# Will this change to a Trainium2 kernel pass its check?

The kernel runs 3 model parts in a row (bertl, olmo1, exaone) on the 8 cores of one Trainium2 chip. It is written with Tile and Bass and kept as a source tree under src/, which a build step joins into one file. The check builds it, runs it in the instruction-level simulator with the race detector on, and compares the outputs with a reference. The source before the change passes.

## The change

~~~diff
--- a/src/schedule.py
+++ b/src/schedule.py
@@ -28,6 +28,7 @@
 from src.olmo1.config import SLICES
 STAGES = ["start", "q0", "q1", "a1", "u0", "d0", "u1", "d1", "qa", "qb", "ab", "ga", "da", "gb0", "gb1", "gb2", "gb3", "db", "tail"]
 RINGS = {"mm": [0, 1, 2], "up": [0, 1, 2, 5], "ln": [3, 5], "pv": [5], "sc": [3, 4], "tp": [6, 7], "l3": [5, 6, 7], "sums": [3, 4, 6, 7]}
+WARM = "warm"
 SEMS = 18
 IN_ORDER = {ENG.PE, ENG.Activation, ENG.DVE, ENG.Pool, ENG.SP}
 def plan():
@@ -56,7 +57,12 @@
     yield from e_load.down_weights(cx)
 def run_order(cx, stages):
     for s in stages:
-        lead(cx.loads, s) if isinstance(s, int) else lead(s, 1)
+        if s is WARM:
+            warm(cx, 2)
+        elif isinstance(s, int):
+            lead(cx.loads, s)
+        else:
+            lead(s, 1)
 def first_layer(cx):
     scalar, vector = cx.nc.scalar.copy, cx.nc.vector.tensor_copy
     act.want(cx, act.EXP)
@@ -93,7 +99,9 @@
     norm0, project1, norm1 = b_oproj.finish(cx, 0), b_oproj.project(cx, 1), b_oproj.finish(cx, 1)
     lead(norm0, 1)
     cx.enter("u0")
-    drain(project1, norm0)
+    drain(project1)
+    warm(cx, 4, "sc")
+    drain(norm0)
     lead(norm1, 1)
     cx.stream.hold(cx.live["b_x1", 0])
     o_load.qkv_weights(cx, "lo")
@@ -105,7 +113,7 @@
     fold = o_load.fold_qkv_weights(cx)
     scalar(cx.new("o_vec")[:], cx.t["o_vec16"][:])
     drain(b_oproj.residual(cx, 0))
-    warm(cx, 4, "sc")
+    warm(cx, 6, "sc")
     up0 = b_ffn.up(cx, 0)
     drain(up0)
     cx.enter("d0")
@@ -146,11 +154,11 @@
     qkv1, norm0 = o_entry.qkv(cx, 1), o_norm.run(cx, 0)
     a123, g0 = o_attention.run(cx, (1, 2, 3)), o_ffn.gate(cx, 0, ["ab", "ga", "ga", "ga"])
     run_order(cx, [qkv1, 1, qkv1, qkv1, 1, qkv1, qkv1, 1, qkv1, qkv1, a123, 1])
-    run_order(cx, [qkv1, norm0, a123, norm0, qkv1, 1, a123, qkv1, qkv1, 1])
+    run_order(cx, [qkv1, norm0, a123, norm0, qkv1, 1, WARM, a123, WARM, qkv1, qkv1, 1])
     drain(norm0, qkv1)
     lead(cx.loads, 2)
     cx.enter("ab")
-    run_order(cx, [a123, a123, 1, a123, 1, a123, 1, g0, a123, a123, g0, a123])
+    run_order(cx, [WARM, a123, WARM, a123, 1, WARM, a123, 1, a123, 1, g0, a123, a123, g0, a123])
     drain(a123)
     run_order(cx, [g0, g0])
     cx.enter("ga")
~~~

## Review

The change adds warm calls in new places of the schedule: one with count 4 and the ring "sc", others with count 2 and the default ring. It also raises an existing "sc" call from 4 to 6. The question: where is warm defined, and which lines of src/ call it?

~~~text
$ grep -rnE '\bwarm\b|WARM|"warm' src
src/schedule.py:12:from src.common.matmul import warm
src/schedule.py:63:    warm(cx, 7)
src/schedule.py:101:    warm(cx, 6, "sc")
src/schedule.py:108:    warm(cx, 4, "sc")
src/schedule.py:142:        warm(cx, 2)
src/common/consts.py:15:        bf("warm", (512,), first, last),
src/common/matmul.py:21:def warm(cx, n, role="mm"):
src/common/matmul.py:22:    if "warm" not in cx.t:
src/common/matmul.py:23:        cx.nc.vector.memset(cx.new("warm")[:], 0.0)
src/common/matmul.py:24:    zero, bank = cx.t["warm"], cx.bank(role, [P, 512])
~~~

The function warm is defined at src/common/matmul.py line 21, takes a bank from cx.bank(role, [P, 512]), and is called at schedule.py lines 63, 101, 108 and 142. The question: what instructions does it issue?

~~~text
$ cat -n src/common/matmul.py | sed -n '1,70p'
1	from src.common.dims import BF16, P
2	from src.common.order import arrived
3	def accumulate(cx, out, pairs, first=True, last=True, section=False):
4	    end = len(pairs) - 1
5	    for i, (lhsT, rhs) in enumerate(pairs):
6	        cx.last_pe = ins = cx.nc.tensor.matmul(out, lhsT, rhs, start=first and i == 0, stop=last and i == end)
7	        section or arrived(cx, ins)
8	    return ins
9	def side_by_side(cx, role, rows, chunks, banks=1):
10	    stride = 32 if rows <= 32 else 64
11	    outs = []
12	    while len(outs) < chunks:
13	        group = [cx.bank(role, [P, 512]) for _ in range(banks)]
14	        outs += [group[i % banks][at : at + rows, :] for i, at in enumerate(range(0, P, stride))]
15	    return outs[:chunks]
16	def accumulate_chunks(cx, outs, steps):
17	    for i, (lhsT, rhs) in enumerate(steps):
18	        for n, out in enumerate(outs):
19	            cx.last_pe = cx.nc.tensor.matmul(out, lhsT, rhs(n), start=i == 0, stop=i == len(steps) - 1)
20	            arrived(cx, cx.last_pe)
21	def warm(cx, n, role="mm"):
22	    if "warm" not in cx.t:
23	        cx.nc.vector.memset(cx.new("warm")[:], 0.0)
24	    zero, bank = cx.t["warm"], cx.bank(role, [P, 512])
25	    for i in range(n):
26	        cx.nc.tensor.matmul(bank[:], zero[:, :P], zero[:], start=i == 0, stop=i == n - 1)
27	def flip(cx, src, blocks, tokens, evacuate, group=8):
28	    per = min(blocks, 1024 // tokens, group)
29	    view = src.rearrange("t (p k) -> t k p", k=blocks)
30	    for k0 in range(0, blocks, per):
31	        n = min(per, blocks - k0)
32	        bank = cx.bank("tp", [P, per, tokens], dtype=BF16)
33	        for i in range(n):
34	            cx.nc.tensor.transpose(bank[:, i, :], view[:, k0 + i, :], cx.t["ident"][:tokens, :tokens])
35	        evacuate(bank[:, :n, :], k0, n)
~~~

The grep placed the schedule's warm calls at schedule.py lines 63 to 142. The question: what are plan and the stages?

~~~text
$ cat -n src/schedule.py | sed -n '1,80p'
1	from contextlib import ExitStack
2	from src.bertl import attention as b_attention
3	from src.bertl import ffn as b_ffn
4	from src.bertl import finish as b_finish
5	from src.bertl import load as b_load
6	from src.bertl import oproj as b_oproj
7	from src.bertl import plan as b_plan
8	from src.bertl import qkv as b_qkv
9	from src.common import act, consts, exchange, home, inbox
10	from src.common.context import Ctx
11	from src.common.dims import BF16, CORES, ENG
12	from src.common.matmul import warm
13	from src.common.order import drain, lead, some, weave
14	from src.exaone import attention as e_attention
15	from src.exaone import ffn as e_ffn
16	from src.exaone import keys as e_keys
17	from src.exaone import load as e_load
18	from src.exaone import oproj as e_oproj
19	from src.exaone import plan as e_plan
20	from src.exaone import qkv as e_qkv
21	from src.olmo1 import attention as o_attention
22	from src.olmo1 import entry as o_entry
23	from src.olmo1 import ffn as o_ffn
24	from src.olmo1 import finish as o_finish
25	from src.olmo1 import load as o_load
26	from src.olmo1 import norm as o_norm
27	from src.olmo1 import plan as o_plan
28	from src.olmo1.config import SLICES
29	STAGES = ["start", "q0", "q1", "a1", "u0", "d0", "u1", "d1", "qa", "qb", "ab", "ga", "da", "gb0", "gb1", "gb2", "gb3", "db", "tail"]
30	RINGS = {"mm": [0, 1, 2], "up": [0, 1, 2, 5], "ln": [3, 5], "pv": [5], "sc": [3, 4], "tp": [6, 7], "l3": [5, 6, 7], "sums": [3, 4, 6, 7]}
31	SEMS = 18
32	IN_ORDER = {ENG.PE, ENG.Activation, ENG.DVE, ENG.Pool, ENG.SP}
33	def plan():
34	    return inbox.plan("start", "tail") + consts.plan("start", "tail") + b_plan.buffers() + o_plan.buffers() + e_plan.buffers()
35	def run(tc, ins, outs):
36	    with ExitStack() as stack:
37	        cx = Ctx(tc, ins, outs, stack, plan(), STAGES, RINGS)
38	        cx.y0 = [tc.nc.dram_tensor(f"y0_{s}", [CORES, 48, 1024], BF16) for s in range(2)]
39	        cx.y1 = tc.nc.dram_tensor("y1_0", [CORES, 16, 2048], BF16)
40	        drams = [d[:, :, :] for d in [*cx.y0, cx.y1]]
41	        stack.enter_context(exchange.opened(cx, inbox.SIZES, drams, SEMS))
42	        stack.enter_context(tc.manual_schedule(engines=IN_ORDER))
43	        both_last(cx, second_layer(cx, first_layer(cx)))
44	def loads(cx):
45	    yield from o_load.tables(cx)
46	    yield from e_load.past(cx, "k")
47	    yield from o_load.o_weights(cx)
48	    for s in range(SLICES):
49	        yield from o_load.gate_weights(cx, s)
50	    yield from o_load.down_weights(cx)
51	    yield from e_load.qkv_weights(cx)
52	    yield from e_load.past(cx, "v")
53	    yield from e_load.o_weights(cx)
54	    for n in ("gate", "up"):
55	        yield from e_load.gate_weights(cx, n)
56	    yield from e_load.down_weights(cx)
57	def run_order(cx, stages):
58	    for s in stages:
59	        lead(cx.loads, s) if isinstance(s, int) else lead(s, 1)
60	def first_layer(cx):
61	    scalar, vector = cx.nc.scalar.copy, cx.nc.vector.tensor_copy
62	    act.want(cx, act.EXP)
63	    warm(cx, 7)
64	    consts.build(cx)
65	    cx.loads = loads(cx)
66	    b_load.first(cx)
67	    b_load.o_weights(cx)
68	    b_load.up_weights(cx)
69	    o_load.vectors(cx, cx.nc.sync)
70	    e_load.vectors(cx, cx.nc.sync)
71	    b_wdown = b_load.down_weights(cx)
72	    lead(b_wdown, 1)
73	    cx.core = cx.nc.gpsimd.partition_id()
74	    b_load.residuals(cx, 0)
75	    b_load.residuals(cx, 1)
76	    consts.build_mine(cx)
77	    o_load.constants(cx)
78	    cx.enter("q0")
79	    qkv0 = b_qkv.run(cx, 0)
80	    lead(qkv0, 3)
~~~

The lines of the stages with new warm calls have not been printed in full. The question: what stands before and after each insertion point from line 81 to line 160 of schedule.py?

~~~text
$ cat -n src/schedule.py | sed -n '81,160p'
81	    b_load.vectors(cx, "qvec", vector)
82	    drain(qkv0)
83	    cx.enter("q1")
84	    mixes, qkv1 = b_attention.run(cx), b_qkv.run(cx, 1)
85	    for pieces in (2, 1, 1, 2, 1, 1):
86	        lead(mixes, 1)
87	        lead(qkv1, pieces)
88	    drain(qkv1, mixes)
89	    cx.stream.hold(cx.live["b_mix", 1])
90	    drain(b_wdown)
91	    b_load.vectors(cx, "fvec", scalar)
92	    drain(b_oproj.project(cx, 0))
93	    norm0, project1, norm1 = b_oproj.finish(cx, 0), b_oproj.project(cx, 1), b_oproj.finish(cx, 1)
94	    lead(norm0, 1)
95	    cx.enter("u0")
96	    drain(project1, norm0)
97	    lead(norm1, 1)
98	    cx.stream.hold(cx.live["b_x1", 0])
99	    o_load.qkv_weights(cx, "lo")
100	    o_load.qkv_weights(cx, "hi")
101	    warm(cx, 6, "sc")
102	    drain(norm1)
103	    e_load.tables(cx)
104	    e_load.constants(cx)
105	    fold = o_load.fold_qkv_weights(cx)
106	    scalar(cx.new("o_vec")[:], cx.t["o_vec16"][:])
107	    drain(b_oproj.residual(cx, 0))
108	    warm(cx, 4, "sc")
109	    up0 = b_ffn.up(cx, 0)
110	    drain(up0)
111	    cx.enter("d0")
112	    down0 = b_ffn.down(cx, 0, ("dve", "act"))
113	    cx.stream.hold(cx.live["b_x1", 1])
114	    lead(cx.loads, 6)
115	    drain(b_oproj.residual(cx, 1), down0, some(fold, 3))
116	    cx.enter("u1")
117	    up1 = b_ffn.up(cx, 1)
118	    run_order(cx, [up1, up1, fold, up1, fold, up1, fold])
119	    drain(up1)
120	    act.want(cx, act.EXP)
121	    return fold
122	def second_layer(cx, fold):
123	    f0, n0 = b_finish.run(cx, 0), o_entry.norm(cx, 0)
124	    cx.enter("d1")
125	    d1 = b_ffn.down(cx, 1, ("act", "act"))
126	    cx.stream.hold(cx.live["b_sums", 0])
127	    run_order(cx, [f0, 4, d1, f0, d1, d1, n0])
128	    keys = e_keys.turn(cx, "ddaaaaaa")
129	    drain(d1, n0, fold, o_load.turn_tables(cx))
130	    lead(keys, 2)
131	    cx.stream.hold(cx.live["o_n", 0])
132	    lead(cx.loads, 4)
133	    cx.enter("qa")
134	    qkv0 = o_entry.qkv(cx, 0)
135	    f1, n1 = b_finish.run(cx, 1), o_entry.norm(cx, 1)
136	    run_order(cx, [f1, f1, *[qkv0] * 3, keys, *[qkv0] * 3, keys, n1, *[qkv0] * 3, keys, *[qkv0] * 3, keys])
137	    drain(n1, qkv0, keys)
138	    cx.enter("qb")
139	    a0 = o_attention.run(cx, (0,))
140	    for _ in range(4):
141	        lead(a0, 1)
142	        warm(cx, 2)
143	    drain(a0)
144	    cx.stream.hold(cx.live["o_n", 1])
145	    lead(cx.loads, 2)
146	    qkv1, norm0 = o_entry.qkv(cx, 1), o_norm.run(cx, 0)
147	    a123, g0 = o_attention.run(cx, (1, 2, 3)), o_ffn.gate(cx, 0, ["ab", "ga", "ga", "ga"])
148	    run_order(cx, [qkv1, 1, qkv1, qkv1, 1, qkv1, qkv1, 1, qkv1, qkv1, a123, 1])
149	    run_order(cx, [qkv1, norm0, a123, norm0, qkv1, 1, a123, qkv1, qkv1, 1])
150	    drain(norm0, qkv1)
151	    lead(cx.loads, 2)
152	    cx.enter("ab")
153	    run_order(cx, [a123, a123, 1, a123, 1, a123, 1, g0, a123, a123, g0, a123])
154	    drain(a123)
155	    run_order(cx, [g0, g0])
156	    cx.enter("ga")
157	    n1 = o_norm.run(cx, 1)
158	    run_order(cx, [g0, 1, g0] * 4 + [n1, n1, g0, n1])
159	    drain(g0)
160	    return n1
~~~

warm takes one bank per call. Hazards opened: a bank of "mm" or "sc" taken while a suspended piece still holds it; PE order blocking on an unissued release. The question: where does cx.bank lead?

~~~text
$ cat -n src/common/context.py | sed -n '1,80p'
1	from src.common.arena import Arena
2	from src.common.pipe import Pipe
3	from src.common.stream import Stream
4	class Tiles(dict):
5	    def __init__(self, arena):
6	        self.arena = arena
7	    def __getitem__(self, name):
8	        if name in self.arena.plan:
9	            self.arena.alive(name)
10	        return super().__getitem__(name)
11	class Ctx:
12	    def __init__(self, tc, ins, outs, stack, bufs, stages, rings):
13	        whole = lambda h: h[(slice(None),) * len(h.shape)]
14	        self.tc, self.nc = tc, tc.nc
15	        self.ins, self.outs = {k: whole(v) for k, v in ins.items()}, [whole(o) for o in outs]
16	        self.arena = Arena(tc, stack, bufs, stages, rings)
17	        self.t, self.live = Tiles(self.arena), {}
18	        self.stream, self.pipe, self.last_pe = Stream(self), Pipe(self), None
19	    def new(self, name):
20	        self.t[name] = self.arena.new(name)
21	        return self.t[name]
22	    def bank(self, role, shape, **kw):
23	        return self.arena.bank(role, shape, **kw)
24	    def enter(self, stage):
25	        self.arena.enter(stage)
~~~

The stages "qb" and "ab" get warm calls around pieces of a123. The question: which banks does the attention of olmo1 take, by which role, and which of them are held across its yields?

~~~text
$ cat -n src/olmo1/attention.py | sed -n '1,80p'
1	from src.common import softmax
2	from src.common.dims import P
3	from src.common.matmul import accumulate
4	from src.common.order import pipeline
5	from src.olmo1.config import E, HEADS
6	from src.olmo1.plan import part_in
7	def run(cx, tiles):
8	    nc, t, live, sums = cx.nc, cx.t, {}, cx.ex.set()
9	    def score(i, h):
10	        live[i, h] = scores = cx.bank("sc", [P, (i + 1) * P])
11	        at = slice(i * P, (i + 1) * P)
12	        nc.tensor.matmul(scores[:], t["o_qT"][:, h, at], t["o_kT"][:, h, : at.stop], start=True, stop=False)
13	        nc.tensor.matmul(scores[:, at], t["ident"][:], t["o_mask"][:], start=False, stop=True)
14	    def exp(i, h):
15	        raw, col = cx.arena.slot("o_raw_p"), cx.arena.slot("o_col")
16	        softmax.exp(cx, live[i, h][:], raw[:, : (i + 1) * P], col)
17	        live[i, h] = raw, col
18	    def divide(i, h):
19	        prob, (raw, col) = cx.arena.slot("o_p"), live[i, h]
20	        softmax.divide(cx, prob[:, : (i + 1) * P], raw[:, : (i + 1) * P], col)
21	        live[i, h] = prob
22	    def turn(i, h):
23	        probT = cx.arena.slot("o_pT")
24	        softmax.turn(cx, live[i, h], probT[:, : i + 1, :], i + 1, (nc.vector.tensor_copy, nc.scalar.copy)[h])
25	        live[i, h] = probT
26	    def mixing(i, h):
27	        bank = cx.bank("pv", [P, P])
28	        accumulate(cx, bank[:], [(t["o_v"][:, k, h * E : (h + 1) * E], live[i, h][:, k, :]) for k in range(i + 1)])
29	        if h == 0:
30	            live[i] = cx.arena.slot("o_mix")
31	        nc.vector.tensor_copy(live[i][:, h, :], bank[:])
32	    def output(i, h):
33	        if h == HEADS - 1:
34	            project(cx, i, live[i], sums)
35	            if i == tiles[-1]:
36	                sums.close()
37	    units = [(i, h) for h in range(HEADS) for i in tiles]
38	    yield from pipeline(units, (0, score), (0, exp), (1, divide), (2, turn), (3, mixing), (4, output))
39	def project(cx, j, mix, sums):
40	    for n in range(4):
41	        part = cx.arena.slot("o_part")
42	        at = slice(n * 512, (n + 1) * 512)
43	        weights = [cx.t[f"o_wo.{h}"] for h in range(HEADS)]
44	        pairs = [(mix[:, h, :], w[:, at]) for h, w in enumerate(weights)]
45	        cx.pipe.copy("project", ("act", "dve", "act", "act")[n], cx.bank("mm", [P, 512]), pairs, part[:], [mix, *weights], part)
46	        sums.scatter(part_in(cx, j)[:, at], part[:], "R (S i) n -> S (R i) n")
~~~

The piece qkv1 comes from src/olmo1/entry.py. The question: does a suspended qkv1 hold a bank of the ring "mm" when the two warm calls of line 149 take one?

~~~text
$ cat -n src/olmo1/entry.py | sed -n '1,80p'
1	from src.common.dims import ALU, CORES, OWN, P
2	from src.common.matmul import accumulate, flip
3	from src.common.norms import Layer
4	from src.common.softmax import turn
5	from src.olmo1.config import E, EPS, GROUPS, HEADS, KHALF, SCALE, own, span
6	from src.olmo1.plan import NORMED, NORMED_PARTS, ROWS, normed_block, normed_in
7	def norm(cx, g):
8	    nc, x = cx.nc, cx.t[f"b_y0.{g}"]
9	    norm = Layer(cx, f"o_n1.{g}")
10	    for i in range(2):
11	        norm.feed(x[:, i * 512 : (i + 1) * 512])
12	    norm.close(EPS)
13	    n, nT = cx.new(f"o_n.{g}"), cx.new(f"o_nT.{g}")
14	    norm.norm(n[:], x[:])
15	    yield
16	    per, batches = KHALF // NORMED_PARTS[g], []
17	    def out(bank, k0, c):
18	        nc.vector.tensor_copy(nT[:, k0 : k0 + c, :], bank[:, :, ROWS - own(g) :])
19	        batches.append((normed_in(cx, g, k0 // per), nT[:, k0 : k0 + c, :]))
20	    flip(cx, n, KHALF, ROWS, out, group=per)
21	    cx.live["o_n", g] = cx.ex.spread(*batches) if g else cx.ex.gather(*batches[0], "R p k t -> S p R k t")
22	    yield
23	def by_sender(ap):
24	    return ap.rearrange("p (j r i) -> p r j i", r=CORES, i=OWN)
25	def gathered(ap):
26	    return ap.rearrange("p (r j i) -> p r j i", r=CORES, i=OWN)
27	def qkv(cx, g):
28	    nc, t, at = cx.nc, cx.t, span(g)
29	    if g == 0:
30	        for n in ("o_qT", "o_kT", "o_v"):
31	            cx.new(n)
32	    width = at.stop - at.start
33	    late = []
34	    for h in range(HEADS):
35	        banks = [cx.bank("mm", [P, width]) for _ in "qkv"]
36	        for half in range(2):
37	            for part, (n, scale) in enumerate((("o_qT", SCALE), ("o_kT", 1.0), ("o_v", 1.0))):
38	                cols = slice((part * HEADS + h) * E, (part * HEADS + h + 1) * E)
39	                blocks = range(half * KHALF // 2, (half + 1) * KHALF // 2)
40	                pairs = [(t["o_wqkv"][:, k, cols], normed_block(cx, g, k)) for k in blocks]
41	                if half:
42	                    raw = cx.arena.slot("o_raw")
43	                    evacuate = lambda bank: nc.scalar.mul(by_sender(raw[:, :width]), gathered(bank), scale)
44	                    operands = [t["o_wqkv"], t[NORMED[g]]]
45	                    cx.pipe.run("qkv", "act", banks[part], pairs, evacuate, operands, [raw], first=False)
46	                    late.append((n, raw[:, :width], h))
47	                else:
48	                    accumulate(cx, banks[part][:], pairs, last=False)
49	                yield
50	                if len(late) > (2, 1)[g] or late and not half:
51	                    place(cx, g, *late.pop(0))
52	    for one in late:
53	        place(cx, g, *one)
54	    yield
55	def place(cx, g, n, raw, h):
56	    t, at = cx.t, span(g)
57	    if n == "o_v":
58	        tiles = slice(GROUPS[g][0], GROUPS[g][-1] + 1)
59	        turn(cx, raw, t[n][:, tiles, h * E : (h + 1) * E], len(GROUPS[g]), cx.nc.scalar.copy)
60	    else:
61	        rotate(cx, raw, t[n][:, h, at], at)
62	def rotate(cx, raw, dst, at):
63	    v, t = cx.nc.vector, cx.t
64	    width = at.stop - at.start
65	    turned, scaled = (cx.arena.slot(n)[:, :width] for n in ("o_turn", "o_scaled"))
66	    swapped = cx.bank("sc", [P, width])
67	    cx.nc.tensor.matmul(swapped[:], t["o_swap"][:], raw, start=True, stop=True)
68	    v.tensor_tensor(scaled, raw, t["o_cos"][:, at], ALU.mult)
69	    v.tensor_tensor(turned, swapped[:], t["o_sin"][:, at], ALU.mult)
70	    v.tensor_tensor(dst, scaled, turned, ALU.add)
~~~

In entry.py line 35 qkv takes three banks of "mm" per head and keeps them over yields into half 1; RINGS lists three for "mm". With line 149 the warm calls stand after the ninth lead of qkv1. The number of yields of qkv1 in entry.py lines 34 to 49 follows from HEADS, the two halves and q, k and v. The question: what value does HEADS have in the configuration of olmo1?

~~~text
$ grep -rnE . src/olmo1/config.py
1:from src.common.dims import ALL, CORES, OWN, P
2:T, D, F = 512, 2048, 8192
3:TILES = T // P
4:GROUPS = ((0,), (1, 2, 3))
5:HEADS = 2
6:E = 128
7:SCALE = 0.088388348
8:EPS = 1e-6
9:KD = D // P
10:KHALF = KD // 2
11:HALF = D // 2
12:KF = F // CORES // P
13:SLICES = 4
14:QKV = 3 * HEADS * E
15:SPEC = {
16:    "olmo1_w_q": (None, ALL), "olmo1_w_k": (None, ALL), "olmo1_w_v": (None, ALL), "olmo1_w_o": (ALL, None),
17:    "olmo1_w_gate": (None, ALL), "olmo1_w_up": (None, ALL), "olmo1_w_down": (ALL, None),
18:}
19:def own(g):
20:    return len(GROUPS[g]) * OWN
21:def span(g):
22:    return slice(GROUPS[g][0] * P, (GROUPS[g][-1] + 1) * P)
~~~

HEADS is 2, so the ninth lead of qkv1 ends half 0 of head 1 with its three "mm" banks holding open sums; half 1 resumes them with first=False from the tenth lead. The question: how does arena.bank pick the next bank, and with what tile call does it hand it out?

~~~text
$ cat -n src/common/arena.py | sed -n '72,110p'
72	    def bank(self, role, shape, dtype=F32):
73	        ring = self.rings[role]
74	        at = ring[self.turn[role] % len(ring)]
75	        self.turn[role] += 1
76	        self.count += 1
77	        size = 4 if dtype == F32 else 2
78	        for d in shape[1:]:
79	            size *= d
80	        assert size <= BANK_BYTES, shape
81	        return self.psum.tile(shape, dtype, offset=at * BANK_BYTES, name=f"{role}{self.count}")
82	def ring(make, name, slots, *rest):
83	    return [make(f"{name}.{i}", *rest) for i in range(slots)]
84	def bf(name, free, first, last, parts=P):
85	    return Buf(name, free, BF16, first, last, parts)
86	def f32(name, free, first, last, parts=P):
87	    return Buf(name, free, F32, first, last, parts)
~~~

The arena passes an explicit offset to tile. The question: which lines of docs speak of tile release, of offset, of overlap and of a deadlock in Tile?

~~~text
$ grep -rnE 'release|offset=|overlap|deadlock' docs
(library or docs, not printed)
~~~

arena.bank gives tiles by offset alone at line 81, and the ring turns on. Tile offsets are described in docs/trainium-docs/programming-models/02-tile.md at line 48. The question: what follows when the older of two overlapping tiles is used after the newer one is written?

~~~text
$ cat -n docs/trainium-docs/programming-models/02-tile.md | sed -n '24,90p'
(library or docs, not printed)
~~~

In 02-tile.md, line 48 says a tile's first write waits for the last use of earlier tiles written on its bytes. The question: what does Tile do when written order and a data wait contradict each other on one engine?

~~~text
$ cat -n docs/trainium-docs/programming-models/02-tile.md | sed -n '182,225p'
(library or docs, not printed)
~~~

02-tile.md line 206 says of the order written in a manual_schedule region: if the pool slot for which an instruction waits is freed only by a later instruction of the same engine, the compile ends in a deadlock. In qkv1 the open banks at the changed line 149 may be that case. The question for the check: does the build stop there?

## Verdict

1. The change adds warm(cx, 4, "sc") in "u0", raises line 108 to 6 matmuls, and adds default-role "mm" warms in "qb" and "ab".
2. Heaviest risk: entry.py line 35 takes three "mm" banks per head, and RINGS gives "mm" three offsets. Each half yields three times (HEADS = 2), so leads 1 to 6 are head 0. Line 148 leads qkv1 7 times; the changed line 149 twice more before WARM. At 7 + 2 = 9, half 0 of head 1 is written in q, k and v, and half 1 is not.
3. The first WARM takes the q bank's offset (arena.py lines 74 and 81). a123 has had one lead in line 148 and two in the changed line 149 by the second WARM, so its project (lag 4, attention.py lines 38 and 45) has not moved the ring. The second WARM takes the k bank's.
4. Now warm's first PE matmul waits for the last use of q's tile (02-tile.md line 48), which is the half 1 sum and its scalar evacuation, written at lead 10. PE is in IN_ORDER (schedule.py lines 32 and 42), so the wait blocks its own release: line 206 names this a deadlock.
5. "ab": line 150 drained qkv1, and project fills and copies each bank in one step (attention.py line 45); closed.
6. Result: the build stops.

Forecast: deadlock.

## The check

~~~text
tile_stack_bertl_olmo1_exaone.py: 41 modules, 1833 lines
E   concourse.bass_interp.DeadlockException: Deadlock detected!
E   Tile mm119_9038 (needed by I-9039, InstMatmult from src/common/matmul.py:26) is waiting for a slot of tag 'offset=0 bytes=2048 bufs=1 align_bytes=32' of pool 'banks' (bufs=1); all of that tag's slots are held by mm111_8961.
E   If the tiles on a line above must be live at the same time, raise bufs= for their tag or give some of them another tag.
E   If tiles on the same bytes must be live at the same time, give one of them other bytes, for example with offset= or a larger ring window.
Core 0 deadlocked waiting for tile slot mm119_9038 (space=PSUM, bytes=262144, tag=Some("offset=0 bytes=2048 bufs=1 align_bytes=32_banks_98")) in I-9039
(cores stuck: [0]; every core's waits and its program are in check.log)
1 failed
~~~

## Finding the cause

The build stopped on tile mm119_9038, needed by a matmul of warm at matmul.py line 26, at offset 0 held by mm111_8961. The question: what does check.log show of these two tiles and of schedule.py?

~~~text
$ grep -rnE 'mm11[1-9]_|mm12[0-9]_|schedule.py:[0-9]+' check.log
54915:Core 0, ins I-19129, BassTilePoolBoundary (release boundary of pool banks) from src/schedule.py:37 deadlocked waiting for instruction I-9858, InstTensorTensor from src/olmo1/norm.py:35 to complete in instruction I-19129
54916:Core 0, ins I-19129, BassTilePoolBoundary (release boundary of pool banks) from src/schedule.py:37 deadlocked waiting for instruction I-15748, InstMatmult from src/exaone/attention.py:48 to complete in instruction I-19129
54917:Core 0, ins I-19129, BassTilePoolBoundary (release boundary of pool banks) from src/schedule.py:37 deadlocked waiting for instruction I-15698, InstMatmult from src/common/matmul.py:6 to complete in instruction I-19129
54918:Core 0, ins I-19129, BassTilePoolBoundary (release boundary of pool banks) from src/schedule.py:37 deadlocked waiting for instruction I-16579, InstMatmult from src/exaone/ffn.py:13 to complete in instruction I-19129
54919:Core 0, ins I-19129, BassTilePoolBoundary (release boundary of pool banks) from src/schedule.py:37 deadlocked waiting for instruction I-9204, InstMatmult from src/common/matmul.py:26 to complete in instruction I-19129
54920:Core 0, ins I-19129, BassTilePoolBoundary (release boundary of pool banks) from src/schedule.py:37 deadlocked waiting for instruction I-15371, InstMatmult from src/exaone/attention.py:15 to complete in instruction I-19129
54921:Core 0, ins I-19129, BassTilePoolBoundary (release boundary of pool banks) from src/schedule.py:37 deadlocked waiting for instruction I-15044, InstMatmult from src/exaone/qkv.py:19 to complete in instruction I-19129
54922:Core 0, ins I-19129, BassTilePoolBoundary (release boundary of pool banks) from src/schedule.py:37 deadlocked waiting for instruction I-15321, InstMatmult from src/exaone/attention.py:15 to complete in instruction I-19129
54923:Core 0, ins I-19129, BassTilePoolBoundary (release boundary of pool banks) from src/schedule.py:37 deadlocked waiting for instruction I-20003, InstRemoteWaitInc from src/common/pipe.py:11 to complete in instruction I-19129
54924:Core 0, ins I-19129, BassTilePoolBoundary (release boundary of pool banks) from src/schedule.py:37 deadlocked waiting for instruction I-9104, InstTensorTensor from src/olmo1/norm.py:35 to complete in instruction I-19129
54925:Core 0, ins I-19129, BassTilePoolBoundary (release boundary of pool banks) from src/schedule.py:37 deadlocked waiting for instruction I-16479, InstMatmult from src/exaone/sums.py:38 to complete in instruction I-19129
54926:Core 0, ins I-19129, BassTilePoolBoundary (release boundary of pool banks) from src/schedule.py:37 deadlocked waiting for instruction I-9381, InstRemoteWaitInc from src/common/pipe.py:11 to complete in instruction I-19129
54927:Core 0, ins I-19129, BassTilePoolBoundary (release boundary of pool banks) from src/schedule.py:37 deadlocked waiting for instruction I-19122, InstMatmult from src/exaone/ffn.py:37 to complete in instruction I-19129
[cut]
~~~

A patch may move the warm of run_order to the ring "sc", whose scores are made in attention.py line 10 and read through softmax.exp in the same step. The question: does softmax.py keep a bank of "sc" in use beyond exp?

~~~text
$ cat -n src/common/softmax.py | sed -n '1,30p'
1	from src.common.act import activation
2	from src.common.dims import ACT, ALU, AX, BF16, P
3	def exp(cx, scores, prob, col):
4	    cx.nc.vector.tensor_reduce(col[:, 0:1], scores, AX.X, ALU.max, negate=True)
5	    activation(cx, prob, scores, ACT.Exp, bias=col[:, 0:1], accum_out=col[:, 1:2])
6	def divide(cx, out, prob, col):
7	    v = cx.nc.vector
8	    v.reciprocal(col[:, 2:3], col[:, 1:2])
9	    v.tensor_scalar(out, prob, col[:, 2:3], None, ALU.mult)
10	def turn(cx, prob, dst, blocks, copy):
11	    bank = cx.bank("tp", [P, blocks, P], dtype=BF16)
12	    for b in range(blocks):
13	        cx.nc.tensor.transpose(bank[:, b, :], prob[:, b * P : (b + 1) * P], cx.t["ident"][:])
14	    copy(dst, bank[:])
~~~

The roles "ln" and "sums" of RINGS share offset 3 with "sc", and f1 of line 136 comes from src/bertl/finish.py. The question: does f1 end its "ln" banks within its two leads of line 136?

~~~text
$ cat -n src/bertl/finish.py | sed -n '1,50p'
1	from src.bertl.config import EPS, HALF, MINE, SEGMENTS, TILES
2	from src.bertl.plan import part_in
3	from src.common import home
4	from src.common.consts import fold_mates
5	from src.common.dims import CORES, OWN
6	from src.common.matmul import accumulate_chunks, side_by_side
7	from src.common.norms import Layer
8	def run(cx, s):
9	    t = cx.t
10	    norm, banks = Layer(cx, f"b_n2.{s}"), side_by_side(cx, "ln", MINE, 2)
11	    halves = [slice(n * HALF, (n + 1) * HALF) for n in range(2)]
12	    steps = [(t["resid"][:], lambda n: t[f"b_x1.{s}"][:, halves[n]])]
13	    steps += [(w, lambda n, sums=sums: sums[:, halves[n]]) for w, sums in zip(fold_mates(cx), part_in(cx, s))]
14	    accumulate_chunks(cx, banks, steps)
15	    for bank in banks:
16	        norm.feed(bank)
17	    yield
18	    norm.close(EPS)
19	    z, y0 = cx.new(f"b_z.{s}"), cx.new(f"b_y0.{s}")
20	    for at, bank in zip(halves, banks):
21	        norm.centre(z[:, at], bank, t["b_gm"][:, at])
22	    for at in halves:
23	        norm.scale(y0[:, at], z[:, at], t["b_bm"][:, at])
24	    yield
25	def output(cx):
26	    batch = lambda s: (lambda r: [(cx.y0[s][r, :, :], cx.t[f"b_y0.{s}"][:])], cx.y0[s][:, :, :], True)
27	    home.send(cx, *[batch(s) for s in range(SEGMENTS)])
28	def store(cx, s):
29	    out = cx.outs[0].rearrange("(s j r i) n -> s j r i n", s=2, r=CORES, i=OWN)
30	    for j in range(TILES):
31	        cx.nc.sync.dma_start(out=out[s, j], in_=cx.y0[s][:, OWN * j : OWN * (j + 1), :])
~~~

The line numbers in schedule.py have moved with the change, and the patch needs whole lines of run_order. The question: what are the exact lines around the call warm(cx, 2) of run_order?

~~~text
$ cat -n src/schedule.py | sed -n '56,68p'
56	        yield from e_load.gate_weights(cx, n)
57	    yield from e_load.down_weights(cx)
58	def run_order(cx, stages):
59	    for s in stages:
60	        if s is WARM:
61	            warm(cx, 2)
62	        elif isinstance(s, int):
63	            lead(cx.loads, s)
64	        else:
65	            lead(s, 1)
66	def first_layer(cx):
67	    scalar, vector = cx.nc.scalar.copy, cx.nc.vector.tensor_copy
68	    act.want(cx, act.EXP)
~~~

In bertl/finish.py the banks have their last use before the second yield, which line 136 reaches, and softmax.exp reads its scores in the same step. More "sc" calls shift that ring's turn. The question: which lines of exaone take a bank, and of what role?

~~~text
$ grep -rnE 'bank\(|side_by_side\(' src/exaone
src/exaone/sums.py:16:    bank = cx.bank("l3", [P, QUARTER])
src/exaone/sums.py:35:    bank = cx.bank("l3", [P, KD, B])
src/exaone/sums.py:46:    ms = cx.bank("l3", [P, B])
src/exaone/attention.py:10:    banks = [cx.bank("sc", [P, B, HALF, G]) for _ in range(2)]
src/exaone/attention.py:35:    sums = cx.bank("l3", [P, BG])
src/exaone/attention.py:38:    out = cx.bank("l3", [P, B // 2, G])
src/exaone/attention.py:68:    turned = cx.bank("l3", [BG, P], dtype=m16.dtype)
src/exaone/attention.py:73:    bank = cx.bank("l3", [B, G])
src/exaone/ffn.py:10:        bank, part = cx.bank("l3", [P, KF * P]), cx.new(f"e_sum{n}")
src/exaone/ffn.py:17:    bank = cx.bank("l3", [P, 2, KF, B])
src/exaone/ffn.py:35:        bank = cx.bank("l3", [B, per, KD])
src/exaone/qkv.py:15:    tiles, sums = cx.bank("l3", [P, QKV]), cx.new("e_qkv4")
src/exaone/qkv.py:22:    bank = cx.bank("l3", [B, QKV])
src/exaone/qkv.py:45:    bank = cx.bank("l3", [P, G, B], dtype=BF16)
src/exaone/keys.py:7:        bank = cx.bank("tp", [P, 2 * per, P], dtype=BF16)
~~~

The grep covered src/exaone alone, and src/olmo1/finish.py has not been printed. The question: does it take a bank of "sc", and is that bank kept across a yield, so that a shifted turn could matter?

~~~text
$ cat -n src/olmo1/finish.py | sed -n '1,50p'
1	from src.common import home
2	from src.common.consts import PAD
3	from src.common.dims import ALU, CORES, OWN, P
4	from src.common.order import arrived
5	from src.olmo1.plan import part_in, y1_in
6	STRIDE = 32
7	AT = [(slice(n * STRIDE, n * STRIDE + OWN), slice(n * 512, (n + 1) * 512)) for n in range(4)]
8	def rows(cx):
9	    out = cx.new("o_rows")
10	    cx.nc.gpsimd.memset(out[:], 0.0)
11	    for here, cols in AT:
12	        for j in range(3):
13	            cx.nc.gpsimd.dma_start(out=out[here, j, :], in_=cx.t["o_x16.1"][j * OWN : (j + 1) * OWN, cols])
14	def run(cx, j):
15	    nc, bank = cx.nc, cx.bank(("mm", "sc")[j > 1], [P, 512])
16	    for n, (_, cols) in enumerate(AT):
17	        out = bank[n * STRIDE : (n + 1) * STRIDE, :]
18	        fold = cx.t["fold"][:, PAD : PAD + STRIDE]
19	        arrived(cx, nc.tensor.matmul(out, fold, part_in(cx, j)[:, cols], start=True, stop=True))
20	    y1 = cx.new(f"o_y1.{j}")
21	    if j:
22	        nc.vector.tensor_tensor(y1[:], bank[:], cx.t["o_rows"][:, j - 1, :], ALU.add)
23	        cx.live["o_y1", j] = y1
24	    else:
25	        nc.scalar.copy(y1[:], bank[:])
26	        moves = lambda r: [(cx.y1[r, :, cols], y1[here, :]) for here, cols in AT]
27	        home.send(cx, (moves, cx.y1[:, :, :], True))
28	    yield
29	def send(cx, *tiles):
30	    def batch(j):
31	        tile, y1 = y1_in(cx, j), cx.live["o_y1", j]
32	        moves = lambda r: [(tile[r * OWN : (r + 1) * OWN, cols], y1[here, :]) for here, cols in AT]
33	        return moves, tile, True
34	    home.send(cx, *[batch(j) for j in tiles])
35	def store(cx, j):
36	    out = cx.outs[1][j * P : (j + 1) * P, :]
37	    if j == 0:
38	        cx.nc.sync.dma_start(out=out.rearrange("(r i) n -> r i n", r=CORES), in_=cx.y1[:, :, :])
39	    else:
40	        cx.nc.sync.dma_start(out=out, in_=y1_in(cx, j))
~~~

In olmo1/finish.py lines 15 to 25 the "sc" bank is filled and read before the yield; exaone/attention.py line 10 takes two "sc" banks at once. The five WARM entries and the new warm of "u0" add 5 + 1 = 6 "sc" turns, and 6 modulo 2 is 0. The question: does the kernel pass with run_order's warm on "sc"?

The build stops because mm119_9038, the bank of warm (matmul.py line 26), needs offset 0, held by mm111_8961. qkv in entry.py line 35 takes three "mm" banks for a head, the whole ring, and finishes their sums in half 1 after yields. The run_order call of line 148 in the old source leads qkv1 7 times; the changed call after it leads it twice more before its first WARM, so 7 + 2 = 9 and the three banks of head 1 stay open. The WARM that the change put there takes the bank of q by turn. Its first matmul waits for the last use of the q bank, which is written later, at the tenth lead. PE keeps the written order, so neither can go first. The same holds for the second WARM.

~~~diff
--- a/src/schedule.py
+++ b/src/schedule.py
@@ -58,7 +58,7 @@
 def run_order(cx, stages):
     for s in stages:
         if s is WARM:
-            warm(cx, 2)
+            warm(cx, 2, "sc")
         elif isinstance(s, int):
             lead(cx.loads, s)
         else:
~~~

The check will likely pass. The "sc" banks at offsets 3 and 4 have their last use written before each WARM, since attention.py reads its scores and rotate reads its swapped bank in the same step, so the written order on PE can run. All five WARM entries and their matmuls stay.

~~~text
tile_stack_bertl_olmo1_exaone.py: 41 modules, 1833 lines
Relative error of output 0 in the simulator: 4.140e-03
Relative error of output 1 in the simulator: 7.400e-03
Relative error of output 2 in the simulator: 1.053e-02
1 passed
~~~

## Why

In src/olmo1/entry.py, qkv takes three "mm" banks per head, the whole ring. The changed run_order call in "qb" puts WARM after the ninth lead of qkv1, before half 1 of head 1 is written. The build stopped: mm119_9038, needed by warm's matmul (src/common/matmul.py line 26), waited for offset 0, held by mm111_8961. The half 1 sum that finishes q's bank is written later on PE, which is in IN_ORDER, and its scalar evacuation follows that sum. With all five WARM entries on "sc" the check passed; the runs do not isolate which entries had to move.

In the source before the change and in the version that passed, no other "mm" bank was taken while qkv1 had a head's three banks open; the version that took one there failed.

Read before the verdict: src/common/matmul.py:1-70, src/schedule.py:1-80, src/schedule.py:81-160, src/common/context.py:1-80, src/olmo1/attention.py:1-80, src/olmo1/entry.py:1-80, src/common/arena.py:72-110, docs/trainium-docs/programming-models/02-tile.md:24-90, docs/trainium-docs/programming-models/02-tile.md:182-225.
